# Will this change to a Trainium2 kernel pass its check?

The kernel runs 4 model parts in a row (aimv2, gmlpb, mamba370, rnnt) on the 8 cores of one Trainium2 chip. It is written with Tile and Bass and kept as a source tree under src/, which a build step joins into one file. The check builds it, runs it in the instruction-level simulator with the race detector on, and compares the outputs with a reference. The source before the change passes.

## The change

~~~diff
--- a/src/aimv2/attention.py
+++ b/src/aimv2/attention.py
@@ -10,7 +10,7 @@
 from src.common.pe import warm
 from src.common.section import behind, finished, section
 from src.gmlpb import offset
-from src.gmlpb.position import Turn, pad, permute
+from src.gmlpb.position import Turn, permute
 WEIGHTS = {1: "k", 2: "q", 3: "v"}
 FRONT = ("SQ0", "SQ1", "RT0", "SC0", "RT1", "T0", "SC1", "T1", "D0", "SQ2", "Wk", "D1", "RT2", "SC2", "k0a", "SQ3", "T2", "Wq", "RT3", "Ek0a",
          "D2", "q0a", "SC3", "SQ5", "T3", "Eq0a", "SQ4", "D3", "RT4", "SQ6", "SC4", "k0b", "SC5", "Ek0b", "T4", "SQ7", "q0b", "SQ8", "D4", "T5",
@@ -71,8 +71,6 @@
         k.pool.hold(nc.tensor)
         consts.rest(k)
         k.pool.hold(nc.gpsimd)
-        padded = pad(k, nc.gpsimd, k.pool, "recv2")
-        k.pool.hold(nc.gpsimd)
         permute(k, range(4, 8))
         permuted = k.pool.n
         s.need(nc.gpsimd, "SC9")
@@ -111,7 +109,6 @@
         finished(k, "wposT", *turned[2:])
         finished(k, "send1a", s.at["PD1"])
         finished(k, "send1b", s.at["PD2"])
-        finished(k, "recv2", (k.pool, padded))
         finished(k, ["rows", "cols", "urows", "ucols"], (vector_lane, rows), (k.dve, columns))
         finished(k, ["brows", "blhs", "spread", "h0"], (vector_lane, rows), (k.act, spread), (k.pe, counts[3]))
         finished(k, ["xo_0", "xo_1"], (own_lane, own))
--- a/src/aimv2/dense.py
+++ b/src/aimv2/dense.py
@@ -3,11 +3,12 @@
 from src.aimv2.project import Own
 from src.common import vectors
 from src.common.dims import ACT, GELU, LN_EXP, SILU
-from src.common.section import finished, section
+from src.common.section import behind as ending, finished, section
 from src.gmlpb import dense_in
 from src.gmlpb.loads import constants
-from src.gmlpb.position import Turn, pad
+from src.gmlpb.position import Turn
 from src.mamba370 import weights
+EARLY = 3
 ISSUE = {1: "down01", 2: "win1", 4: "win2", 5: "down10"}
 def dense(k):
     nc = k.nc
@@ -34,8 +35,6 @@
         for _ in range(2):
             copied = turn.copy(nc.scalar, k.act)
         def behind(g):
-            if g == 0:
-                pad(k, nc.vector, k.dve, "wposT")
             if g in ISSUE:
                 k.stream.issue(ISSUE[g])
             if g == 1:
@@ -47,6 +46,7 @@
         k.act(nc.scalar.activation(k["hf"][:], k["spread"][:, vectors.A_LOG], ACT.Exp))
         copied[0].hold(nc.tensor, copied[1])
         k.dve.hold(nc.tensor, ready[-2])
+        weights.tap_diagonals(k)
         pieces = [(k.bank[6], slice(0, 384)), (k.bank[4], slice(384, 512))]
         counts = [first_sums(k, 0, bank, cols=cols, late=(gate_up.GROUPS[-1][0], ready[-1])) for bank, cols in pieces]
         k.io[0].hold(nc.tensor, rows)
@@ -66,14 +66,19 @@
         counts = dense_in.first_half(k, banks)
         k.act.hold(nc.tensor, done[1])
         turn.tiles(seconds[0:2], 2)
-        sums = gate_up.later(k, 0, (k.bank[6], k.bank[4]))
+        pairs = (k.bank[6], k.bank[4]), seconds[0:2]
+        sums = gate_up.later(k, 0, pairs[0])
+        k.pe.hold(nc.sync, sums[1])
+        k.stream.issue("wout1")
         gelued = list(dense_in.gelu_first(k, counts, banks))
         for _ in range(2):
             turned = turn.copy(nc.vector, k.dve)
-        end = gate_up.later_out(k, 0, (k.bank[6], k.bank[4]), sums)
+        turned[0].hold(nc.tensor, turned[1])
+        gate_up.later(k, 1, pairs[1], 0, EARLY)
+        end = gate_up.later_out(k, 0, pairs[0], sums)
         finished(k, "wposT", turned)
         for b, c in zip((0, 3, 1, 2), [done[2], *gelued]):
             finished(k, f"bank{b}", (k.act, c))
-        finished(k, ["bank4", "bank6"], (k.dve, end))
-        finished(k, ["bank5", "bank7"], turned)
+        finished(k, ["bank4", "bank6", "hid"], (k.dve, end))
+        ending(k)
 
--- a/src/aimv2/gate_up.py
+++ b/src/aimv2/gate_up.py
@@ -31,8 +31,10 @@
     return counts
 def ahead(k, g, pair):
     _sums(k, pair, AHEAD[g], LAST, OWN, False)
-def later(k, g, pair):
-    return _sums(k, pair, LATER[g], LAST, D)
+def later(k, g, pair, lo=0, hi=None):
+    f0, cnt = LATER[g]
+    hi = cnt if hi is None else hi
+    return _sums(k, [p[:, D * lo:] for p in pair], (f0 + lo, hi - lo), LAST, D)
 def _tokens(g, bank):
     return bank[:, 0:D * LATER[g][1]].rearrange("p (i t) -> p i t", t=D)
 def later_tanh(k, g, bank, count):
--- a/src/gmlpb/config.py
+++ b/src/gmlpb/config.py
@@ -1,6 +1,7 @@
 T, DIM, HALF, OURS = 768, 512, 1536, 192
 TILES = 12
 U_GROUPS = [(0, 5), (5, 5), (10, 2)]
+RUN, RUNS = 16, 6
 def features(t):
     return [(OURS * t, 128)] if t < 8 else [(2 * OURS * (t - 8) + 128 + OURS * i, 64) for i in range(2)]
 def parts(q):
--- a/src/gmlpb/dense_out.py
+++ b/src/gmlpb/dense_out.py
@@ -3,16 +3,17 @@
 from src.common.dims import ABC, ALU, LN_EXP
 from src.common.pe import Feed, warm
 from src.common.section import behind, finished, section
+from src.gmlpb.spatial import FIRST
 from src.mamba370.own import norm_in, turned
 from src.rnnt import drive, loop
 def dense_out(k):
     nc, pe, dve = k.nc, k.pe, k.dve
     with section(k, "gmlpb_out"):
         nc.scalar.preload_act_table_set(LN_EXP)
-        prod, y = k["prod"], k["y1"]
+        prod, y, out = k["prod"], k["y1"], k.bank[4]
         u, row = k["uT"], slice(96, 97)
         k.stream.ready(nc.tensor, "wout0", "wout1")
-        nc.tensor.matmul(k.bank[5][0:ABC, :], k["ones"][row, 0:ABC], k["brow"][row, 0:512], start=True, stop=False)
+        nc.tensor.matmul(out[0:ABC, :], k["ones"][row, 0:ABC], k["brow"][row, 0:512], start=True, stop=False)
         for g in range(3):
             tiles = slice(4 * g, 4 * g + 4)
             if g < 2:
@@ -25,34 +26,34 @@
                 dve.hold(nc.sync)
                 k.stream.issue("down11")
             for t in range(4 * g, 4 * g + 4):
-                mm = nc.tensor.matmul(k.bank[5][0:ABC, :], prod[:, t, :], k[f"wout{t // 6}"][:, t % 6, :], start=False, stop=t == 11)
+                mm = nc.tensor.matmul(out[0:ABC, :], prod[:, t, :], k[f"wout{t // 6}"][:, t % 6, :], start=False, stop=t == 11)
         c = pe(mm)
-        multiplied = gate_up.later_mul(k, 1, (k.bank[0], k.bank[3]))
-        finished(k, "hid", (dve, multiplied))
         for h in range(2):
             k.stream.release(f"wout{h}", pe, c)
         pe.hold(nc.vector, c)
-        added = dve(nc.vector.tensor_tensor(y[:], k.bank[5][0:ABC, :], k["y0_0"][:, 0:512], ALU.add))
+        added = dve(nc.vector.tensor_tensor(y[:], out[0:ABC, :], k["y0_0"][:, 0:512], ALU.add))
         finished(k, "y1", (dve, added))
         k.first.take(5)
-        dve.hold(nc.tensor, multiplied)
-        rest = Feed(rest_sums(k, k.bank[0], 0, 4))
-        rest.take()
-        sent = norm_in(k, added, k.bank[6])
+        sent = norm_in(k, added, k.bank[0])
         finished(k, "send4", (dve, sent))
         copied = turned(k, added, k.bank[1])
         finished(k, "y1T", (k.act, copied))
+        multiplied = gate_up.later_mul(k, 1, (k.bank[5], k.bank[7]))
+        finished(k, "hid", (dve, multiplied))
         k.first.drain()
         summed = pe.n
-        first_part(k, k.bank[7], summed)
+        dve.hold(nc.vector, multiplied)
+        first_part(k, k.bank[FIRST], summed)
         loop.first(k, k.bank[3])
         drive.bias_columns(k)
+        dve.hold(nc.tensor, multiplied)
+        rest = Feed(rest_sums(k, k.bank[2], 0, 2))
         rest.drain()
         summed = pe.n
-        last = warm(k, k.bank[4], 2)
+        last = warm(k, k.bank[4], 1)
         k.pool(nc.gpsimd.memset(k["pre"][:, :, 0:4], 0.0))
-        rest_out(k, k.bank[0], summed, "x1_1")
-        finished(k, ["bank0", "bank1", "bank3", "bank5", "bank6", "bank7"], (pe, summed), (dve, dve.n), (k.act, copied))
+        rest_out(k, k.bank[2], summed, "x1_1")
+        finished(k, [f"bank{b}" for b in (0, 1, 2, 3, 5, FIRST, 7)], (pe, summed), (dve, dve.n), (k.act, copied))
         finished(k, "bank4", (pe, last))
         behind(k)
 
--- a/src/gmlpb/plan.py
+++ b/src/gmlpb/plan.py
@@ -1,13 +1,13 @@
 from src.common.arena import CONST, EXTRA, RECV
 from src.common.arena import WORK as W
 from src.common.dims import ABC, BF16, CORES, F32
-from src.gmlpb.config import DIM, HALF, T, TILES
+from src.gmlpb.config import DIM, HALF, OURS, RUN, RUNS, T, TILES
 WPP = [W + 12352, W + 13888, W + 16640, W + 18176, *(EXTRA + 1536 * i for i in range(4))]
 PLAN = {
-    **{f"wpp{i}": (WPP[i], [ABC, CORES, ABC], BF16) for i in range(8)},
+    **{f"wpp{i}": (WPP[i], [ABC, RUNS, CORES * RUN], BF16) for i in range(8)},
     "y1": (W + 15552, [ABC, DIM], BF16),
-    "wposT": (W + 20480, [128, CORES, T], BF16),
-    "goff": (W + 41728, [128, 2, T], F32),
+    "wposT": (W + 20480, [128, RUNS, T], BF16),
+    "goff": (W + 29696, [128, 2, T], BF16),
     "wsum": (CONST + 4448, [ABC, CORES], F32),
     "wdiag": (W + 51200, [ABC + 1, CORES, ABC], BF16),
     "brow": (W + 47872, [128, HALF], BF16),
@@ -20,7 +20,7 @@
     "prod": (W + 55968, [128, TILES, ABC], BF16),
     "gvn": (W + 59040, [ABC, HALF], BF16),
     "uT": (W + 62112, [128, TILES, ABC], BF16),
-    "recv2": (RECV + 2560, [128, CORES, 192], BF16),
+    "recv2": (RECV + 2560, [128, RUNS, OURS], BF16),
     "recv3_0": (RECV + 5632, [128, CORES, ABC], BF16),
     "recv3_1": (RECV + 7168, [128, CORES, ABC], BF16),
 }
--- a/src/gmlpb/position.py
+++ b/src/gmlpb/position.py
@@ -1,15 +1,16 @@
-from src.common.dims import A, AB, ABC, BF16
-def pad(k, engine, lane, name):
-    return lane(engine.memset(k[name][ABC:128], 0.0))
+from src.common.dims import ABC, BF16
+from src.gmlpb.config import RUN, RUNS
 def permute(k, tiles):
-    g = k.nc.gpsimd
+    g, copy = k.nc.gpsimd, k.nc.gpsimd.tensor_copy
     for t in tiles:
         name = f"wp{t // 4}"
         k.stream.ready(g, name)
-        src, out = k[name][:, t % 4, :], k[f"wpp{t}"]
-        g.tensor_copy(out[:, :, 0:A].rearrange("p c (i j) -> p c i j", i=10), src[:, 0:480].rearrange("p (i c j) -> p c i j", i=10, c=8))
-        g.tensor_copy(out[:, :, A:AB], src[:, 480:512].rearrange("p (c r) -> p c r", c=8))
-        c = k.pool(g.tensor_copy(out[:, :, AB:ABC], src[:, 512:768].rearrange("p (c r) -> p c r", c=8)))
+        src, out = k[name][:, t % 4, :], k[f"wpp{t}"][:].rearrange("p q (c t) -> p q c t", t=RUN)
+        last = src[:, 512:768].rearrange("p (c r) -> p c r", c=8)
+        copy(out[:, :, :, 0:10], src[:, 0:480].rearrange("p (i c j) -> p j c i", i=10, c=8))
+        copy(out[:, 0:4, :, 10], src[:, 480:512].rearrange("p (c r) -> p r c", c=8))
+        copy(out[:, 4:6, :, 10], last[:, :, 0:2].rearrange("p c r -> p r c"))
+        c = k.pool(copy(out[:, :, :, 11:16], last[:, :, 2:32].rearrange("p c (t q) -> p q c t", q=RUNS)))
         if t % 4 == 3:
             k.stream.release(name, k.pool, c)
 class Turn:
@@ -18,14 +19,14 @@
     def tiles(self, banks, first):
         k = self.k
         for t, bank in enumerate(banks, first):
-            ps = bank[:].bitcast(BF16)[0:ABC, 0:768].rearrange("p (c t) -> p c t", c=8)
-            for c in range(8):
-                last = k.nc.tensor.transpose(ps[:, c], k[f"wpp{t}"][:, c, :], k["ident"][0:ABC, 0:ABC])
+            ps = bank[:].bitcast(BF16)[:, 0:RUNS * ABC].rearrange("p (q t) -> p q t", q=RUNS)
+            for q in range(RUNS):
+                last = k.nc.tensor.transpose(ps[:, q], k[f"wpp{t}"][:, q, :], k["ident"][0:ABC, 0:ABC])
             self.open.append((t, ps, k.pe(last)))
     def copy(self, engine, lane):
         k = self.k
         t, ps, count = self.open.pop(0)
         k.pe.hold(engine, count)
         copy = engine.copy if engine is k.nc.scalar else engine.tensor_copy
-        return lane, lane(copy(k["wposT"][0:ABC, :, ABC * t:ABC * t + ABC], ps))
+        return lane, lane(copy(k["wposT"][:, :, ABC * t:ABC * t + ABC], ps))
 
--- a/src/gmlpb/spatial.py
+++ b/src/gmlpb/spatial.py
@@ -1,41 +1,35 @@
 from src.aimv2 import gate_up
+from src.aimv2.dense import EARLY
 from src.aimv2.down import first_pieces
 from src.common.dims import ALU
 from src.common.pe import Feed
 from src.common.section import behind, finished, section
-from src.gmlpb.config import parts
-from src.mamba370.weights import tap_diagonals
+from src.gmlpb.config import RUNS, parts
 BANKS = (0, 3, 1, 2)
+FIRST = 6
 def spatial(k):
     nc, pe = k.nc, k.pe
     with section(k, "gmlpb_spatial"):
         recv, wposT = k["recv2"], k["wposT"]
-        copied, started = [], False
+        copied = []
         for q in range(2):
             for th in range(2):
                 ps = k.bank[BANKS[2 * q + th]]
-                for c in range(8):
+                for r in range(RUNS):
                     for rows, cols in parts(q):
-                        mm = nc.tensor.matmul(ps[rows, 0:384], recv[:, c, cols], wposT[:, c, 384 * th:384 * th + 384], start=c == 0, stop=c == 7)
-                    if not started:
-                        started = True
-                        pe.hold(nc.sync, pe(mm))
-                        k.stream.issue("wout1")
+                        mm = nc.tensor.matmul(ps[rows, 0:384], recv[:, r, cols], wposT[:, r, 384 * th:384 * th + 384], start=r == 0, stop=r == RUNS - 1)
                 pe.hold(nc.vector, pe(mm))
                 out, off = (t.rearrange("p (c t) -> p c t", c=4) for t in (ps[:, 0:384], k["goff"][:, q, 384 * th:384 * th + 384]))
                 copied.append((k.dve, k.dve(nc.vector.scalar_tensor_tensor(k[f"send3_{q}"][:, 4 * th:4 * th + 4, :], out, k["ucols"][:, 12 + q:13 + q], off, ALU.mult, ALU.add))))
         for q in range(2):
             finished(k, f"send3_{q}", copied[2 * q + 1])
-        for i in range(2, 4):
-            finished(k, f"bank{BANKS[i]}", copied[i])
+        for b, c in zip(BANKS, copied):
+            finished(k, f"bank{b}", c)
+        pair = (k.bank[5], k.bank[7])
+        sums = gate_up.later(k, 1, pair, EARLY)
+        gate_up.later_tanh(k, 1, pair[0], sums[0])
+        k.first = Feed(first_pieces(k, 1, k.bank[FIRST], 0, 16))
+        k.first.take(3)
+        finished(k, f"bank{FIRST}", (pe, sums[1]))
         behind(k)
-        k.dve.hold(nc.vector)
-        tap_diagonals(k)
-        k.dve.hold(nc.tensor, copied[1][1])
-        pair = (k.bank[0], k.bank[3])
-        sums = gate_up.later(k, 1, pair)
-        gate_up.later_tanh(k, 1, pair[0], sums[0])
-        k.first = Feed(first_pieces(k, 1, k.bank[7], 0, 16))
-        k.first.take(3)
-        finished(k, "bank7", (pe, sums[1]))
 
--- a/src/rnnt/last.py
+++ b/src/rnnt/last.py
@@ -5,11 +5,11 @@
 from src.mamba370 import own
 from src.rnnt import drive, loop, mlp
 LOADS = {0: "rup0", 2: "rup1", 3: "rdn0", 5: "rdn1"}
-REST = (1, 1, 1, 1, 1, 0, 0, 1, 1, 1)
+REST = (1, 1, 1, 1, 1, 0, 1, 1, 1, 1)
 def last(k):
     nc = k.nc
     with section(k, "last"):
-        rest = Feed(rest_sums(k, k.bank[0], 4, 22))
+        rest = Feed(rest_sums(k, k.bank[0], 2, 22))
         padded = k.pool(nc.gpsimd.memset(k["trC"][:], 0.0))
         gained = own.gained(k)
         read = first_out(k, 1, k.bank[0], count=0)
--- a/src/schedule.py
+++ b/src/schedule.py
@@ -2,8 +2,8 @@
 from src.aimv2.attention import attention
 from src.aimv2.dense import dense
 from src.common import exchange, outputs
-from src.common.dims import ABC
 from src.gmlpb import loads as gmlpb_loads
+from src.gmlpb.config import RUN
 from src.gmlpb.dense_out import dense_out
 from src.gmlpb.spatial import spatial
 from src.mamba370 import loads as mamba_loads
@@ -26,7 +26,7 @@
     turn = "R e S t -> S e R t"
     exchange.send(k, (k["recv1a"][:], k["send1a"][:], turn), (k["recv1b"][:], k["send1b"][:], turn))
     dense(k)
-    exchange.send(k, (k["recv2"][0:ABC], k["gvn"][:].rearrange("p (s f) -> p s f", s=8), "R t S f -> S t R f"))
+    exchange.send(k, (k["recv2"][:], k["gvn"][:].rearrange("p (s f) -> p s f", s=8), f"R (t q) S f -> S (R t) q f;t={RUN}"))
     spatial(k)
     exchange.send(k, *[(k[f"recv3_{q}"][:], k[f"send3_{q}"][:], "R f S t -> S f R t") for q in range(2)])
     dense_out(k)
~~~

## Review

The diff moves goff from W + 41728 to W + 29696 as BF16, and changes the shape of wposT, wpp and recv2 in src/gmlpb/plan.py. Which tiles of src/aimv2 are placed between W + 20000 and W + 52000, so that the new extents can be compared with them?

~~~text
$ grep -rnE '\(?(W|WORK|RECV|EXTRA)\b ?(\+|,)|^(WORK|EXTRA|RECV|CONST)|WORK =|RECV =|EXTRA =' src/aimv2
src/aimv2/plan.py:2:from src.common.arena import CONST, EXTRA, RECV
src/aimv2/plan.py:7:    "hT": (W, [128, 8, T], BF16),
src/aimv2/plan.py:8:    "wqkv": (W + 20480, [128, 3, 8, 128], BF16),
src/aimv2/plan.py:9:    "qT": (W + 26624, [128, T], BF16),
src/aimv2/plan.py:10:    "kT": (W + 29184, [128, T], BF16),
src/aimv2/plan.py:11:    "v": (W + 31744, [128, 10, 132], BF16),
src/aimv2/plan.py:12:    "garows": (W + 34400, [128, 8], BF16),
src/aimv2/plan.py:13:    "ga": (W + 34400 + 256, [128, 8], F32),
src/aimv2/plan.py:14:    "stats1": (W + 34688, [128, 2, 16], F32),
src/aimv2/plan.py:15:    "junk": (W + 34816, [128, DIM], BF16),
src/aimv2/plan.py:16:    "squares": (W + 31744, [128, DIM], BF16),
src/aimv2/plan.py:17:    **{f"xn{i}": (W + 36864 + 2048 * i, [128, DIM], BF16) for i in range(XN)},
src/aimv2/plan.py:18:    **{f"xt{i}": (W + 45056 + 2048 * i, [128, DIM], BF16) for i in range(TILES)},
src/aimv2/plan.py:19:    **{f"pT{i}": (W + 38912 + 1024 * i, [128, 512], BF16) for i in range(PT)},
src/aimv2/plan.py:20:    "diag": (W + 47104, [128, 4, 128], BF16),
src/aimv2/plan.py:21:    "nmb0": (W + 48128, [128, 512], BF16),
src/aimv2/plan.py:22:    "nmb1": (W + 49152, [128, 512], BF16),
src/aimv2/plan.py:23:    "mixn": (W + 50176, [128, 4, 128], BF16),
src/aimv2/plan.py:24:    "send1a": (RECV + 14848, [128, 8, ABC], BF16),
src/aimv2/plan.py:25:    "send1b": (EXTRA + 6144, [128, 8, D], BF16),
src/aimv2/plan.py:29:    "recv1a": (RECV, [128, 8, ABC], BF16),
src/aimv2/plan.py:30:    "recv1b": (RECV + 1536, [128, 8, D], BF16),
src/aimv2/plan.py:31:    "x1_0": (W, [ABC, DIM], F32),
src/aimv2/plan.py:32:    "x1_1": (W + 4096, [128, 512], F32),
src/aimv2/plan.py:33:    "h2_0": (W + 6144, [ABC, DIM], BF16),
src/aimv2/plan.py:34:    "h2_1": (W + 8192, [128, 512], BF16),
src/aimv2/plan.py:35:    "h2T": (W + 9216, [128, 8, OWN], BF16),
src/aimv2/plan.py:36:    "y0_0": (W + 12352, [ABC, DIM], BF16),
src/aimv2/plan.py:37:    "y0_1": (W + 14400, [128, 512], BF16),
src/aimv2/plan.py:38:    "stats2": (W + 15424, [128, 16], F32),
src/aimv2/plan.py:39:    "hid": (W + 32768, [128, 22, OWN], BF16),
src/aimv2/plan.py:40:    "sg0": (W + 39808, [128, 3, OWN], BF16),
src/aimv2/plan.py:41:    "sg1": (W + 40768, [128, 3, OWN], BF16),
src/aimv2/plan.py:42:    "x1p": (W + 39808, [ABC, 512], F32),
src/aimv2/plan.py:43:    "dth": (W + 15488, [128, 5, D], BF16),
src/aimv2/plan.py:44:    "dpart": (W + 39808, [128, 5, D], F32),
src/aimv2/plan.py:45:    "xo_0": (W + 59136, [ABC, DIM], BF16),
src/aimv2/plan.py:46:    "xo_1": (W + 61184, [128, 512], BF16),
~~~

In src/aimv2/plan.py the region from W + 29696 holds kT (line 10, from W + 29184) and v (line 11, from W + 31744), and hid begins at W + 32768 (line 39). The new goff has 2 * 768 * 2 = 3072 bytes and ends exactly there. Open hazards: goff over kT and v, the BF16 type of its producer, and a lost wait for hid. Where are goff, wposT, recv2, hid, dth, wdiag, wpp and tap_diagonals used?

~~~text
$ grep -rnE 'goff|wposT|recv2|"hid"|"dth"|wdiag|wpp|tap_diagonals|"gvn"|wout1|"wout' src
src/aimv2/down.py:11:        last = nc.tensor.matmul(bank[0:ABC, cols], k["hid"][:, f, 0:ABC], k[f"down{n}{f // 8}"][:, f % 8, cols], start=f == lo, stop=f == hi - 1)
src/aimv2/down.py:33:            last = nc.tensor.matmul(bank[D * n:D * n + D, :], k["hid"][:, f, ABC:ABC + D], k[f"down{n}{f // 8}"][:, f % 8, :], start=f == lo, stop=f == hi - 1)
src/aimv2/plan.py:39:    "hid": (W + 32768, [128, 22, OWN], BF16),
src/aimv2/plan.py:43:    "dth": (W + 15488, [128, 5, D], BF16),
src/aimv2/dense.py:16:        k.stream.issue("wout0")
src/aimv2/dense.py:38:                pad(k, nc.vector, k.dve, "wposT")
src/aimv2/dense.py:63:        finished(k, "gvn", (k.dve, send))
src/aimv2/dense.py:74:        finished(k, "wposT", turned)
src/aimv2/attention.py:74:        padded = pad(k, nc.gpsimd, k.pool, "recv2")
src/aimv2/attention.py:109:        finished(k, "goff", *added[2:])
src/aimv2/attention.py:110:        finished(k, ["wsum", "wdiag", "prow"], (k.pe, counts[3]))
src/aimv2/attention.py:111:        finished(k, "wposT", *turned[2:])
src/aimv2/attention.py:114:        finished(k, "recv2", (k.pool, padded))
src/aimv2/gate_up.py:41:    return k.act(k.nc.scalar.activation(k["dth"][:, 0:LATER[g][1]], _tokens(g, bank), ACT.Tanh, scale=0.5))
src/aimv2/gate_up.py:45:    k.dve(nc.vector.scalar_tensor_tensor(part, k["dth"][:, 0:cnt], 1.0, _tokens(g, pair[0]), ALU.add, ALU.mult))
src/aimv2/gate_up.py:48:    return k.dve(nc.vector.scalar_tensor_tensor(k["hid"][:, f0:f0 + cnt, ABC:OWN], part, 0.5, _tokens(g, pair[1]), ALU.mult, ALU.mult))
src/aimv2/gate_up.py:53:    nc, act, dve, hid = k.nc, k.act, k.dve, k["hid"]
src/schedule.py:29:    exchange.send(k, (k["recv2"][0:ABC], k["gvn"][:].rearrange("p (s f) -> p s f", s=8), "R t S f -> S t R f"))
src/gmlpb/dense_in.py:47:    return k.dve(k.nc.vector.tensor_scalar(k["gvn"][:], k["gv"][:], st[:, 0:1], st[:, 2:3], ALU.subtract, ALU.mult))
src/gmlpb/plan.py:7:    **{f"wpp{i}": (WPP[i], [ABC, CORES, ABC], BF16) for i in range(8)},
src/gmlpb/plan.py:9:    "wposT": (W + 20480, [128, CORES, T], BF16),
src/gmlpb/plan.py:10:    "goff": (W + 41728, [128, 2, T], F32),
src/gmlpb/plan.py:12:    "wdiag": (W + 51200, [ABC + 1, CORES, ABC], BF16),
src/gmlpb/plan.py:21:    "gvn": (W + 59040, [ABC, HALF], BF16),
src/gmlpb/plan.py:23:    "recv2": (RECV + 2560, [128, CORES, 192], BF16),
src/gmlpb/dense_out.py:14:        k.stream.ready(nc.tensor, "wout0", "wout1")
src/gmlpb/dense_out.py:28:                mm = nc.tensor.matmul(k.bank[5][0:ABC, :], prod[:, t, :], k[f"wout{t // 6}"][:, t % 6, :], start=False, stop=t == 11)
src/gmlpb/dense_out.py:31:        finished(k, "hid", (dve, multiplied))
src/gmlpb/dense_out.py:33:            k.stream.release(f"wout{h}", pe, c)
src/gmlpb/offset.py:10:    g, d, copy = k.nc.gpsimd, k["wdiag"], k.nc.gpsimd.tensor_copy
src/gmlpb/offset.py:23:        last = k.nc.tensor.matmul(bank[rows, 0:384], k["spread"][0:ABC + 1, B_S][:, cols], k["wdiag"][:, 4 * th:4 * th + 4, :], start=True, stop=True)
src/gmlpb/offset.py:29:    return lane, lane(copy(k["goff"][:, q, 384 * th:384 * th + 384], bank[:, 0:384]))
src/gmlpb/loads.py:25:W_OUT = [(f"wout{h}", [128, 6, DIM], _w_out(h)) for h in range(2)]
src/gmlpb/position.py:9:        src, out = k[name][:, t % 4, :], k[f"wpp{t}"]
src/gmlpb/position.py:23:                last = k.nc.tensor.transpose(ps[:, c], k[f"wpp{t}"][:, c, :], k["ident"][0:ABC, 0:ABC])
src/gmlpb/position.py:30:        return lane, lane(copy(k["wposT"][0:ABC, :, ABC * t:ABC * t + ABC], ps))
src/gmlpb/spatial.py:7:from src.mamba370.weights import tap_diagonals
src/gmlpb/spatial.py:12:        recv, wposT = k["recv2"], k["wposT"]
src/gmlpb/spatial.py:19:                        mm = nc.tensor.matmul(ps[rows, 0:384], recv[:, c, cols], wposT[:, c, 384 * th:384 * th + 384], start=c == 0, stop=c == 7)
src/gmlpb/spatial.py:23:                        k.stream.issue("wout1")
(43 lines in all)
~~~

src/aimv2/plan.py line 43 places dth at W + 15488 as [128, 5, D] BF16, and the diff leaves y1 at W + 15552; the diff moves later_mul, which reads dth at src/aimv2/gate_up.py line 45, behind the write of y1. Named hazard: y1 over a live dth. goff and hid stay open. How many groups does LATER[1] have, and what do later, later_mul and later_out wait on?

~~~text
$ cat -n src/aimv2/gate_up.py | sed -n '1,75p'
1	from src.common.dims import ABC, ACT, ALU, D, OWN
2	from src.common.lanes import Ring
3	AHEAD = [(0, 3), (3, 3)]
4	WHOLE = [(6, 2), (8, 2), (10, 2)]
5	PART = [(12, 5), (17, 5)]
6	GROUPS = AHEAD + WHOLE + PART
7	LATER = PART
8	FIRST, LAST, ALL = (0, ABC), (ABC, D), (0, OWN)
9	def _weight(k, which, f):
10	    if f < 20:
11	        name = f"{('gate', 'up')[which]}{f // 4}"
12	        return name, k[name][:, :, 128 * (f % 4):128 * (f % 4) + 128]
13	    return "gu5", k["gu5"][:, which, :, 128 * (f - 20):128 * (f - 20) + 128]
14	def _sums(k, pair, tiles, tokens, width, free=True):
15	    (f0, cnt), (t0, n) = tiles, tokens
16	    for f in range(f0, f0 + cnt):
17	        counts = []
18	        for which in range(2):
19	            name, w = _weight(k, which, f)
20	            k.stream.ready(k.nc.tensor, name)
21	            at = width * (f - f0) + (t0 if width == OWN else 0)
22	            for kt in range(8):
23	                last = k.nc.tensor.matmul(pair[which][:, at:at + n], w[:, kt, :], k["h2T"][:, kt, t0:t0 + n], start=kt == 0, stop=kt == 7)
24	            if f == f0 + cnt - 1 or f % 4 == 3:
25	                counts.append(k.pe(last))
26	        if free and (f % 4 == 3 or f == 21):
27	            for m in ("gate", "up") if f < 20 else ():
28	                k.stream.release(f"{m}{f // 4}", k.pe, k.pe.n)
29	            if f == 21:
30	                k.stream.release("gu5", k.pe, k.pe.n)
31	    return counts
32	def ahead(k, g, pair):
33	    _sums(k, pair, AHEAD[g], LAST, OWN, False)
34	def later(k, g, pair):
35	    return _sums(k, pair, LATER[g], LAST, D)
36	def _tokens(g, bank):
37	    return bank[:, 0:D * LATER[g][1]].rearrange("p (i t) -> p i t", t=D)
38	def later_tanh(k, g, bank, count):
39	    k.pe.hold(k.nc.scalar, count)
40	    k.dve.hold(k.nc.scalar)
41	    return k.act(k.nc.scalar.activation(k["dth"][:, 0:LATER[g][1]], _tokens(g, bank), ACT.Tanh, scale=0.5))
42	def later_mul(k, g, pair, count=0):
43	    nc, (f0, cnt) = k.nc, LATER[g]
44	    part = k["dpart"][:, 0:cnt]
45	    k.dve(nc.vector.scalar_tensor_tensor(part, k["dth"][:, 0:cnt], 1.0, _tokens(g, pair[0]), ALU.add, ALU.mult))
46	    k.pe.hold(nc.vector, count)
47	    k.dve.hold(nc.vector)
48	    return k.dve(nc.vector.scalar_tensor_tensor(k["hid"][:, f0:f0 + cnt, ABC:OWN], part, 0.5, _tokens(g, pair[1]), ALU.mult, ALU.mult))
49	def later_out(k, g, pair, counts):
50	    k.act.hold(k.nc.vector, later_tanh(k, g, pair[0], counts[0]))
51	    return later_mul(k, g, pair, counts[1])
52	def gate_up(k, ready, behind):
53	    nc, act, dve, hid = k.nc, k.act, k.dve, k["hid"]
54	    banks = Ring([(k.bank[2 * i], k.bank[2 * i + 1]) for i in range(2)])
55	    for lane, c in ready:
56	        lane.hold(nc.tensor, c)
57	    sg_read = {}
58	    for g, (f0, cnt) in enumerate(GROUPS):
59	        pair = banks.take(nc.tensor)
60	        tokens, width = (FIRST, OWN) if g < 2 else (ALL, OWN) if g < 5 else (FIRST, ABC)
61	        read = _sums(k, pair, (f0, cnt), tokens, width, g < 5)
62	        sg = k[f"sg{g % 2}"][:].rearrange("p i t -> p (i t)")[:, 0:width * cnt].rearrange("p (i t) -> p i t", t=width)
63	        view = [p[:, 0:width * cnt].rearrange("p (i t) -> p i t", t=width) for p in pair]
64	        k.pe.hold(nc.scalar, read[0])
65	        if g >= 2:
66	            dve.hold(nc.scalar, sg_read[g - 2])
67	        c = act(nc.scalar.activation(sg, view[0], ACT.Silu))
68	        act.hold(nc.vector, c)
69	        k.pe.hold(nc.vector, read[1])
70	        sg_read[g] = dve(nc.vector.tensor_tensor(hid[:, f0:f0 + cnt, 0:width], sg, view[1], ALU.mult))
71	        banks.give((act, c), (dve, sg_read[g]))
72	        behind(g)
73	    return [sg_read[g] for g in range(len(GROUPS))]
~~~

The bytes of dth depend on D. What is the value of D, and where are the functions that place tiles and declare their lives?

~~~text
$ grep -rnE '^(A|AB|ABC|D|OWN|CORES)\b.*=|\bD, |ABC, .*=|"y1"|"goff"|def (section|finished|behind|__getitem__|arena|place|tile)|PLAN\b|\.tile\(' src
src/main.py:2:from src.aimv2.plan import PLAN as AIMV2
src/main.py:3:from src.common.consts import PLAN as CONSTS
src/main.py:6:from src.common.vectors import PLAN as VECTORS
src/main.py:7:from src.gmlpb.plan import PLAN as GMLPB
src/main.py:8:from src.mamba370.plan import PLAN as MAMBA
src/main.py:9:from src.rnnt.plan import PLAN as RNNT
src/main.py:23:def tile_stack_aimv2_gmlpb_mamba370_rnnt_kernel(tc, ins, outs):
src/aimv2/down.py:11:        last = nc.tensor.matmul(bank[0:ABC, cols], k["hid"][:, f, 0:ABC], k[f"down{n}{f // 8}"][:, f % 8, cols], start=f == lo, stop=f == hi - 1)
src/aimv2/down.py:33:            last = nc.tensor.matmul(bank[D * n:D * n + D, :], k["hid"][:, f, ABC:ABC + D], k[f"down{n}{f // 8}"][:, f % 8, :], start=f == lo, stop=f == hi - 1)
src/aimv2/project.py:14:                last = nc.tensor.matmul(k.bank[2][D * n:D * n + D, :], k["recv1b"][:, h, :], k[f"wo{h // 4}"][:, h % 4, 512 * n:512 * n + 512], start=h == 0, stop=h == 7)
src/aimv2/project.py:21:            last = nc.tensor.matmul(k.bank[n][0:ABC, :], k["recv1a"][:, h, :], k[f"wo{h // 4}"][:, h % 4, cols], start=h == 0, stop=h == 7)
src/aimv2/plan.py:4:from src.common.dims import ABC, BF16, D, F32, OWN
src/aimv2/plan.py:6:PLAN = {
src/aimv2/dense.py:36:        def behind(g):
src/aimv2/attention.py:109:        finished(k, "goff", *added[2:])
src/aimv2/loads.py:27:        lane.dma(nc.gpsimd.dma_start(out=d[D * n:D * n + D, :], in_=x[768:1280, 512 * n:512 * n + 512][bass.ds(pid * D, D), :]))
src/aimv2/attend.py:66:    def place(self, b):
src/aimv2/gate_up.py:1:from src.common.dims import ABC, ACT, ALU, D, OWN
src/common/section.py:3:def section(k, name):
src/common/section.py:18:def finished(k, names, *at):
src/common/section.py:25:def behind(k):
src/common/kit.py:7:    def __getitem__(self, b):
src/common/kit.py:26:    def place(self, name, offset, shape, dtype=BF16):
src/common/kit.py:31:    def __getitem__(self, name):
src/common/outputs.py:2:from src.common.dims import A, AB, ABC, B, BF16, C, CORES, D, SEQ
src/common/outputs.py:7:    return [(a, t[0:A, :]), (b, t[A:AB, :])] + ([(c, t[AB:ABC, :])] if n == ABC else [])
src/common/outputs.py:9:    part = lambda n: lambda g: lambda rank: g[D * rank:D * rank + D, 512 * n:512 * n + 512]
src/common/outputs.py:10:    return [(part(n), t[D * n:D * n + D, :]) for n in range(2)]
src/common/outputs.py:27:        return gather(k, ("y1_all", 768, 512, _tokens(k["y1"], ABC)))
src/common/arena.py:18:    def place(self, name, offset, shape, dtype=BF16):
src/common/dims.py:4:CORES = 8
src/common/dims.py:7:A, B, C, D = 60, 4, 32, 64
src/common/dims.py:8:AB, ABC, OWN = A + B, A + B + C, A + B + C + D
src/common/consts.py:3:PLAN = {
src/common/vectors.py:9:PLAN = {
src/common/exchange.py:3:CORES = [list(range(8))]
src/gmlpb/dense_in.py:24:        k.nc.tensor.matmul(banks[j][0:ABC, :], k["ones"][32:33, 0:ABC], k["brow"][32:33, 512 * j:512 * j + 512], start=True, stop=False)
src/gmlpb/dense_in.py:34:            last = nc.tensor.matmul(ps[0:ABC, :], k["ghT"][:, kt, :], k[name][:, kt, c0:c0 + n], start=False, stop=kt == 3)
src/gmlpb/plan.py:6:PLAN = {
src/gmlpb/plan.py:8:    "y1": (W + 15552, [ABC, DIM], BF16),
(56 lines in all)
~~~

src/common/dims.py line 7 gives D = 64, and gate_up.py line 5 gives LATER[1] = (17, 5), so dth holds 5 * 64 * 2 = 640 bytes, W + 15488 to W + 16128, and y1 begins inside it at W + 15552. goff and hid remain open. From the hit on place in src/common/arena.py: how does it treat two names on overlapping bytes?

~~~text
$ cat -n src/common/arena.py | sed -n '1,70p'
1	from concourse import mybir
2	from src.common.dims import BF16, F32
3	KB = 1024
4	TOTAL = 206 * KB
5	CONST = 0
6	RECV = 6 * KB
7	WORK = 22 * KB
8	RING = 86 * KB
9	SLOT = 8 * KB
10	SLOTS = 14
11	EXTRA = RING + SLOT * SLOTS
12	class Arena:
13	    def __init__(self, nc):
14	        self.nc = nc
15	        self.slab = nc.alloc_sbuf_tensor("arena", [128, TOTAL], mybir.dt.uint8)
16	        self.base = 16512
17	        self.bank = [nc.alloc_psum_tensor(f"bank{b}", [128, 512], F32) for b in range(8)]
18	    def place(self, name, offset, shape, dtype=BF16):
19	        return self.nc.alloc_sbuf_tensor_at(name, list(shape), dtype, offset=self.base + offset)
~~~

section, finished and behind are defined at src/common/section.py lines 3, 18 and 25. What do they register, and does any of them add a wait between a read of dth and the write of y1?

~~~text
$ cat -n src/common/section.py | sed -n '1,50p'
1	from contextlib import contextmanager
2	@contextmanager
3	def section(k, name):
4	    for lane in k.lanes:
5	        lane.restart()
6	    k.stream.restart()
7	    k.used, k.early, done = {}, {}, {}
8	    with k.tc.tile_critical(name=name, done=done):
9	        yield
10	        ends = [(lane, lane.n) for lane in k.lanes if lane.n and lane not in k.loose]
11	        for tensor_name, tensor in k.used.items():
12	            for lane, count in k.early.get(tensor_name, ends):
13	                done.setdefault((lane.sem, count), []).append(tensor[:])
14	        for lane in k.lanes:
15	            if lane.n:
16	                done.setdefault((lane.sem, lane.n), [])
17	    k.used = None
18	def finished(k, names, *at):
19	    last = {}
20	    for lane, count in at:
21	        last[lane] = max(count, last.get(lane, 0))
22	    at = tuple(last.items())
23	    for n in [names] if isinstance(names, str) else names:
24	        k.early[n] = at
25	def behind(k):
26	    t = k["scrap"]
27	    k.dve(k.nc.vector.memset(t[0:1, 0:1], 0.0))
28	    k.act(k.nc.scalar.copy(t[32:33, 0:1], k["eps"][32:33, :]))
29	    if k.pool.n:
30	        k.pool.hold(k.nc.gpsimd)
31	        k.pool(k.nc.gpsimd.memset(t[64:65, 0:1], 0.0))
~~~

src/gmlpb/dense_out.py holds the old order of the multiplications and of the write of y1. Which lines stand between the start of the section and the write of y1 in the source before the change?

~~~text
$ cat -n src/gmlpb/dense_out.py | sed -n '1,60p'
1	from src.aimv2 import gate_up
2	from src.aimv2.down import first_part, rest_out, rest_sums
3	from src.common.dims import ABC, ALU, LN_EXP
4	from src.common.pe import Feed, warm
5	from src.common.section import behind, finished, section
6	from src.mamba370.own import norm_in, turned
7	from src.rnnt import drive, loop
8	def dense_out(k):
9	    nc, pe, dve = k.nc, k.pe, k.dve
10	    with section(k, "gmlpb_out"):
11	        nc.scalar.preload_act_table_set(LN_EXP)
12	        prod, y = k["prod"], k["y1"]
13	        u, row = k["uT"], slice(96, 97)
14	        k.stream.ready(nc.tensor, "wout0", "wout1")
15	        nc.tensor.matmul(k.bank[5][0:ABC, :], k["ones"][row, 0:ABC], k["brow"][row, 0:512], start=True, stop=False)
16	        for g in range(3):
17	            tiles = slice(4 * g, 4 * g + 4)
18	            if g < 2:
19	                dve.hold(nc.tensor, dve(nc.vector.tensor_tensor(prod[:, tiles], k["recv3_0"][:, tiles], u[:, tiles], ALU.mult)))
20	            else:
21	                for i in range(2):
22	                    half = slice(64 * i, 64 * i + 64)
23	                    dve.hold(nc.tensor, dve(nc.vector.tensor_tensor(prod[half, tiles], k["recv3_1"][half].rearrange("p (j i) t -> p i j t", i=2)[:, i], u[half, tiles], ALU.mult)))
24	            if g == 0:
25	                dve.hold(nc.sync)
26	                k.stream.issue("down11")
27	            for t in range(4 * g, 4 * g + 4):
28	                mm = nc.tensor.matmul(k.bank[5][0:ABC, :], prod[:, t, :], k[f"wout{t // 6}"][:, t % 6, :], start=False, stop=t == 11)
29	        c = pe(mm)
30	        multiplied = gate_up.later_mul(k, 1, (k.bank[0], k.bank[3]))
31	        finished(k, "hid", (dve, multiplied))
32	        for h in range(2):
33	            k.stream.release(f"wout{h}", pe, c)
34	        pe.hold(nc.vector, c)
35	        added = dve(nc.vector.tensor_tensor(y[:], k.bank[5][0:ABC, :], k["y0_0"][:, 0:512], ALU.add))
36	        finished(k, "y1", (dve, added))
37	        k.first.take(5)
38	        dve.hold(nc.tensor, multiplied)
39	        rest = Feed(rest_sums(k, k.bank[0], 0, 4))
40	        rest.take()
41	        sent = norm_in(k, added, k.bank[6])
42	        finished(k, "send4", (dve, sent))
43	        copied = turned(k, added, k.bank[1])
44	        finished(k, "y1T", (k.act, copied))
45	        k.first.drain()
46	        summed = pe.n
47	        first_part(k, k.bank[7], summed)
48	        loop.first(k, k.bank[3])
49	        drive.bias_columns(k)
50	        rest.drain()
51	        summed = pe.n
52	        last = warm(k, k.bank[4], 2)
53	        k.pool(nc.gpsimd.memset(k["pre"][:, :, 0:4], 0.0))
54	        rest_out(k, k.bank[0], summed, "x1_1")
55	        finished(k, ["bank0", "bank1", "bank3", "bank5", "bank6", "bank7"], (pe, summed), (dve, dve.n), (k.act, copied))
56	        finished(k, "bank4", (pe, last))
57	        behind(k)
~~~

src/common/arena.py lines 18 to 19 place names at fixed offsets without an overlap check, section.py adds no wait between the accesses to dth and y1 (its one hold, line 30 in behind, is on nc.gpsimd, and dense_out calls behind at its end), and dense_out.py line 30 read dth before line 35 wrote y1. The diff reverses that. For goff over kT and v: at which point of the attention section is goff written, and what precedes it?

~~~text
$ cat -n src/aimv2/attention.py | sed -n '52,116p'
52	                 "M": scores.rows, "R": scores.reduce, "CL": scores.close, "CP": scores.spread, "CN": scores.spread_out,
53	                 "S": attend.score, "B": attend.bias, "X": attend.weights, "P": attend.product, "WS": lambda t: offset.row_sum(k, s, t), "NA": attend.normalize, "PL": attend.turn, "PD": attend.place}
54	        def run(names):
55	            for name in names:
56	                if name in ("Wk", "Wq"):
57	                    heads.scale(name[1], w[name[1]], nc.vector, k.dve)
58	                elif name[0] in "kq":
59	                    heads.project(name)
60	                elif name[0:2] in ("Ek", "Eq"):
61	                    heads.project_out(name[1:])
62	                else:
63	                    kind = name.rstrip("0123456789_")
64	                    steps[kind](*[int(n) for n in name[len(kind):].split("_")])
65	        pid = nc.gpsimd.partition_id()
66	        rows = vectors.load(k, vector_lane, pid)
67	        run(FRONT)
68	        s.need(nc.gpsimd, "SQ7")
69	        k.pool.hold(nc.gpsimd)
70	        k.pool(nc.gpsimd.memset(k["v"][:, :, 128:129], 1.0))
71	        k.pool.hold(nc.tensor)
72	        consts.rest(k)
73	        k.pool.hold(nc.gpsimd)
74	        padded = pad(k, nc.gpsimd, k.pool, "recv2")
75	        k.pool.hold(nc.gpsimd)
76	        permute(k, range(4, 8))
77	        permuted = k.pool.n
78	        s.need(nc.gpsimd, "SC9")
79	        own = own_rows(k, own_lane, pid)
80	        run(BACK[:-2])
81	        turn, (first, *banks) = Turn(k), k.bank[0:4]
82	        k.pool.hold(nc.tensor, permuted)
83	        vector_lane.hold(nc.tensor, rows)
84	        spread = vectors.spread_out(k, first, vectors.spread(k, first))
85	        turn.tiles(banks[0:1], 4)
86	        run(BACK[-2:])
87	        turn.tiles(banks[1:3], 5)
88	        left = k.pe.n
89	        k.act.hold(nc.tensor, spread)
90	        turn.tiles([first], 7)
91	        s.need(nc.gpsimd, "V9", "q2")
92	        permute(k, range(4))
93	        vector_lane.hold(nc.gpsimd, rows)
94	        k.pool.hold(nc.tensor, offset.diagonal(k, s))
95	        k.pe.hold(nc.sync, left)
96	        k.stream.issue("gu5")
97	        s.need(nc.tensor, "PD2", "NA2")
98	        engines = ((nc.vector, k.dve), (nc.scalar, k.act))
99	        banks = k.bank[4:8]
100	        counts = [offset.product(k, i, bank) for i, bank in enumerate(banks)]
101	        turned = [turn.copy(*at) for at in engines * 2]
102	        added = [offset.product_out(k, i, bank, counts[i], *engines[i % 2]) for i, bank in enumerate(banks)]
103	        for lane, c in turned[0:2]:
104	            lane.hold(nc.tensor, c)
105	        columns = vectors.turn(k, k.bank[1:3])
106	        lane, c = turned[2]
107	        lane.hold(nc.tensor, c)
108	        warm(k, k.bank[3], 5)
109	        finished(k, "goff", *added[2:])
110	        finished(k, ["wsum", "wdiag", "prow"], (k.pe, counts[3]))
111	        finished(k, "wposT", *turned[2:])
112	        finished(k, "send1a", s.at["PD1"])
113	        finished(k, "send1b", s.at["PD2"])
114	        finished(k, "recv2", (k.pool, padded))
115	        finished(k, ["rows", "cols", "urows", "ucols"], (vector_lane, rows), (k.dve, columns))
116	        finished(k, ["brows", "blhs", "spread", "h0"], (vector_lane, rows), (k.act, spread), (k.pe, counts[3]))
~~~

The new write of y1 and the later read of dth are both issued on nc.vector. From the norm_in call in dense_out.py line 41: which holds and vector instructions does norm_in in src/mamba370/own.py place between them, so that a race report or a read of foreign bytes can be told apart?

~~~text
$ grep -rnE . src/mamba370/own.py
1:from src.common.dims import AB, ACT, ALU, BF16, CORES
2:from src.common.pe import flip, flip_out, mm
3:from src.common.norms import rstd
4:from src.common.section import finished
5:from src.common.vectors import column
6:from src.mamba370.config import INNER
7:def norm_in(k, ready, bank):
8:    nc, dve, act, y, st = k.nc, k.dve, k.act, k["y1"], k["mstats"]
9:    dve.hold(nc.vector, ready)
10:    c = dve(nc.vector.scalar_tensor_tensor(k["mjunk"][:], y[0:AB, :], 1 / 512, y[0:AB, :], ALU.mult, ALU.mult, accum_out=st[0:AB, 0:1]))
11:    act.hold(nc.vector, rstd(k, st[0:AB, 1:2], st[0:AB, 0:1], [(dve, c)]))
12:    c = dve(nc.vector.tensor_scalar(k["hn"][:], y[0:AB, :], st[0:AB, 1:2], None, ALU.mult))
13:    dve.hold(nc.tensor, c)
14:    view, c = flip(k, bank, k["hn"][:], AB, 4)
15:    return flip_out(k, k["send4"][:], view, c)
16:def turned(k, ready, bank):
17:    k.dve.hold(k.nc.tensor, ready)
18:    view, c = flip(k, bank, k["y1"][0:AB, :], AB, 4)
19:    k.pe.hold(k.nc.scalar, c)
20:    return k.act(k.nc.scalar.copy(k["y1T"][:], view))
21:def gained(k):
22:    nc, out = k.nc, []
23:    for f in range(2):
24:        m = k[f"recv5_{f}"]
25:        c = k.dve(nc.vector.tensor_tensor(k["mg"][:, f], m[:], k["gfull"][:, f], ALU.mult))
26:        out.append((c, k.act(nc.scalar.activation(k["sq"][:, f], m[:], ACT.Square))))
27:    return out
28:def squares(k, ready, f, bank):
29:    k.act.hold(k.nc.tensor, ready[f][1])
30:    for c in range(CORES):
31:        last = mm(k, bank[:, 0:AB], k["ones"][:], k["sq"][:, f, c, :], f == c == 0, f == 1 and c == CORES - 1)
32:    return k.pe(last)
33:def scale(k, count, bank):
34:    return rstd(k, k["mrs"][:], bank[:, 0:AB], [(k.pe, count)], 1 / INNER)
35:def w_out(k, ready, bank):
36:    out = _tiles(bank)
37:    k.stream.ready(k.nc.tensor, "mwo0", "mwo1")
38:    for f in range(2):
39:        k.dve.hold(k.nc.tensor, ready[f][0])
40:        for c in range(CORES):
(72 lines in all)
~~~

The diff passes exchange.send a pattern with a suffix after a semicolon and issues wout1 earlier, in dense. In src/common, how do issue, ready and release in the stream choose and await a slot?

~~~text
$ grep -rnE 'def (issue|ready|release|restart|hold|send|_)|split|rearrange|wait|free|slot|turn|pop|partition' src/common
src/common/kit.py:5:    def __init__(self, k):
src/common/kit.py:7:    def __getitem__(self, b):
src/common/kit.py:9:            return [self[i] for i in range(8)[b]]
src/common/kit.py:12:        return self.k.arena.bank[b]
src/common/kit.py:14:    def __init__(self, tc, ins, outs, plans):
src/common/kit.py:21:        self.core = tc.nc.sync.partition_id()
src/common/kit.py:30:        return t
src/common/kit.py:31:    def __getitem__(self, name):
src/common/kit.py:33:            return self.place(name, *self.plan[name])
src/common/kit.py:36:        return self.kept[name]
src/common/outputs.py:3:def _tokens(t, n):
src/common/outputs.py:4:    a = lambda g: lambda rank: g[0:480, :].rearrange("(i c j) f -> c i j f", c=CORES, j=SEQ)[rank]
src/common/outputs.py:7:    return [(a, t[0:A, :]), (b, t[A:AB, :])] + ([(c, t[AB:ABC, :])] if n == ABC else [])
src/common/outputs.py:8:def _last(t):
src/common/outputs.py:10:    return [(part(n), t[D * n:D * n + D, :]) for n in range(2)]
src/common/outputs.py:11:def _halves(t):
src/common/outputs.py:12:    part = lambda j: lambda g: lambda rank: g.rearrange("(i c s) f -> c i s f", c=CORES, s=SEQ)[rank][:, :, 256 * j:256 * j + 256]
src/common/outputs.py:13:    return [(part(j), t[64 * j:64 * j + A]) for j in range(2)]
src/common/outputs.py:17:    return out
src/common/outputs.py:23:                to, fro = (t[:, c:c + cols].rearrange("(a b) f -> b a f", b=by) for t in (to, fro))
src/common/outputs.py:27:        return gather(k, ("y1_all", 768, 512, _tokens(k["y1"], ABC)))
src/common/arena.py:13:    def __init__(self, nc):
src/common/arena.py:19:        return self.nc.alloc_sbuf_tensor_at(name, list(shape), dtype, offset=self.base + offset)
src/common/dims.py:10:    return t[0:480, 0:width].rearrange("(i c j) f -> c i j f", i=STEPS, c=CORES, j=SEQ)
src/common/stream.py:5:    def __init__(self, k, loads, slots):
src/common/stream.py:7:        self.lane = [Lane(k.tc, f"slot{s}") for s in range(SLOTS + 1)]
src/common/stream.py:8:        self.slot = {load[0]: s for load, s in zip(loads, slots, strict=True)}
src/common/stream.py:9:        self.holder, self.freed = {}, set()
src/common/stream.py:13:    def restart(self):
src/common/stream.py:17:        s = self.slot[name]
src/common/stream.py:19:        assert old is None or old in self.freed, f"{name} would overwrite {old}, which is still in use"
src/common/stream.py:20:        for lane, count in self.credit.pop(s, ()):
src/common/stream.py:24:        return self.k.place(name, RING + SLOT * s, shape)
src/common/stream.py:25:    def issue(self, upto):
src/common/stream.py:27:        while upto not in self.holder.values() or self.holder[self.slot[upto]] != upto:
src/common/stream.py:29:            t, lane = self.take(k.nc.sync), self.lane[self.slot[name]]
src/common/stream.py:34:    def ready(self, engine, *names):
src/common/stream.py:37:                self.lane[self.slot[name]].hold(engine, self.arrival[name])
src/common/stream.py:38:    def release(self, name, lane, count, last=True):
src/common/stream.py:39:        s = self.slot[name]
(90 lines in all)
~~~

own.py line 9 holds nc.vector on the write of y1 at the head of norm_in, so the later read of dth is ordered after it. Attention line 102 writes goff after V9 and PD2 were awaited, beside the wposT copies; kT and v readers were not shown. The suffix and the stream remain open. In src/common/kit.py, is dth a single kept tensor, and how is its use registered?

~~~text
$ cat -n src/common/kit.py | sed -n '1,50p'
1	from src.common.arena import Arena
2	from src.common.dims import BF16
3	from src.common.lanes import Lane
4	class Banks:
5	    def __init__(self, k):
6	        self.k = k
7	    def __getitem__(self, b):
8	        if isinstance(b, slice):
9	            return [self[i] for i in range(8)[b]]
10	        if self.k.used is not None:
11	            self.k.used[f"bank{b}"] = self.k.arena.bank[b]
12	        return self.k.arena.bank[b]
13	class Kit:
14	    def __init__(self, tc, ins, outs, plans):
15	        self.tc, self.nc = tc, tc.nc
16	        self.ins, self.outs = {n: t[:] for n, t in ins.items()}, [o[:] for o in outs]
17	        self.arena = Arena(tc.nc)
18	        self.bank = Banks(self)
19	        self.plan = {n: p for plan in plans for n, p in plan.items()}
20	        self.kept, self.used = {}, None
21	        self.core = tc.nc.sync.partition_id()
22	        self.pe, self.act, self.dve, self.pool = self.engine_lanes = [Lane(tc, n) for n in ("pe", "act", "dve", "pool")]
23	        self.io = [Lane(tc, f"io{i}") for i in range(16)]
24	        self.lanes = [*self.engine_lanes, *self.io]
25	        self.loose = set(self.io)
26	    def place(self, name, offset, shape, dtype=BF16):
27	        t = self.kept[name] = self.arena.place(name, offset, shape, dtype)
28	        if self.used is not None:
29	            self.used[name] = t
30	        return t
31	    def __getitem__(self, name):
32	        if name not in self.kept:
33	            return self.place(name, *self.plan[name])
34	        if self.used is not None:
35	            self.used[name] = self.kept[name]
36	        return self.kept[name]
~~~

The hits in src/common/stream.py lines 17 to 39 show a slot with a holder, a freed set and an assertion. What does issue wait on, on nc.sync, for the earlier issue of wout1?

~~~text
$ cat -n src/common/stream.py | sed -n '1,50p'
1	from src.common.arena import RING, SLOT, SLOTS
2	from src.common.lanes import Lane
3	from src.common.section import finished
4	class Stream:
5	    def __init__(self, k, loads, slots):
6	        self.k, self.loads, self.next = k, loads, 0
7	        self.lane = [Lane(k.tc, f"slot{s}") for s in range(SLOTS + 1)]
8	        self.slot = {load[0]: s for load, s in zip(loads, slots, strict=True)}
9	        self.holder, self.freed = {}, set()
10	        self.credit, self.arrival = {}, {}
11	        k.lanes += self.lane
12	        k.loose |= set(self.lane)
13	    def restart(self):
14	        self.credit, self.arrival = {}, {}
15	    def take(self, engine):
16	        name, shape, _ = self.loads[self.next]
17	        s = self.slot[name]
18	        old = self.holder.get(s)
19	        assert old is None or old in self.freed, f"{name} would overwrite {old}, which is still in use"
20	        for lane, count in self.credit.pop(s, ()):
21	            lane.hold(engine, count)
22	        self.holder[s] = name
23	        self.next += 1
24	        return self.k.place(name, RING + SLOT * s, shape)
25	    def issue(self, upto):
26	        k = self.k
27	        while upto not in self.holder.values() or self.holder[self.slot[upto]] != upto:
28	            name, _, parts = self.loads[self.next]
29	            t, lane = self.take(k.nc.sync), self.lane[self.slot[name]]
30	            for where, src in parts(k):
31	                lane.dma(k.nc.sync.dma_start(out=t[where], in_=src))
32	            self.arrival[name] = lane.n
33	            finished(k, name, (lane, lane.n))
34	    def ready(self, engine, *names):
35	        for name in names:
36	            if name in self.arrival:
37	                self.lane[self.slot[name]].hold(engine, self.arrival[name])
38	    def release(self, name, lane, count, last=True):
39	        s = self.slot[name]
40	        arrived = [(self.lane[s], self.arrival[name])] if name in self.arrival else []
41	        finished(self.k, name, *arrived, (lane, count))
42	        if last:
43	            self.credit[s] = ((lane, count),)
44	            self.freed.add(name)
~~~

kit.py lines 26 to 36 keep a tensor at its planned offset and add no refusal for shared bytes; stream.py lines 15 to 33 make issue await the credit of the slot's old holder, but the slot of wout1 was not shown, so that stays open. Does the changed kernel read dth after y1 has overwritten it?

## Verdict

1. The change moves gate_up.later_mul in src/gmlpb/dense_out.py from before the write of y1 to after norm_in and turned.
2. Placement: src/aimv2/plan.py line 43 puts dth at W + 15488. With D = 64 (dims.py line 7) and cnt = 5 (gate_up.py line 5) it has 5 * 64 * 2 = 640 bytes and ends at W + 16128. y1 begins at W + 15552 in the gmlpb plan, inside dth, on the first 96 partitions.
3. Before: later_mul (dense_out.py line 30) read dth, and y1 was written at line 35 on the same engine.
4. Now y1 is written first, and gate_up.py line 45 then reads dth[:, 0:5], which holds y1 from byte 64 on. kit.py lines 26 to 36 and arena.py line 19 do not move or refuse either tensor. own.py line 9 holds nc.vector on the y1 write at the head of norm_in, so the access is ordered: a stale read likely, not a race.
5. goff: 29696 + 2 * 768 * 2 = 32768, where hid begins. It meets kT and v; attention.py lines 91 to 102 write it after the PD2 wait, next to the wposT copies that reached these bytes before. The readers of kT and v were not opened, so this is open.
6. The slot of the earlier wout1 issue, the handling of the exchange suffix and some users of banks 5 and 7 were not shown; open, and weighed below item 4.

Forecast: bad read.

## The check

~~~text
tile_stack_aimv2_gmlpb_mamba370_rnnt.py: 52 modules, 2279 lines
E   concourse.bass_interp.WorkerFailure: Worker process crashed during simulation: 1 (exit code 1), 2 (exit code 1), 3 (exit code 1), 4 (exit code 1), 5 (exit code 1), 6 (exit code 1), 7 (exit code 1), 8 (exit code 1)
E   Worker 1 raised RuntimeError: Attempt to read data for sbuf tensor timed_kernel/dth_2388 (id: 130) accessed memory that's potentially conflicting with
E     - timed_kernel/y1_2542 (debug: Some(OpDebugInfo(OpDebugInfoData { op_name: None, tensorizer_id: None, filename: Some("tile_stack_aimv2_gmlpb_mamba370_rnnt.py"), lineno: Some(42), bass_funcname: Some("common_arena__Arena.place"), kernel_name: Some("test_tile_stack_aimv2_gmlpb_mamba370_rnnt:timed_kernel"), 
E    [len(self.mem_ids) = 225]
E   caused by RuntimeError: in instruction I-2600: OpDebugInfo(OpDebugInfoData { op_name: None, tensorizer_id: None, filename: Some("tile_stack_aimv2_gmlpb_mamba370_rnnt.py"), lineno: Some(1143), bass_funcname: Some("aimv2_gate_up__later_mul"), kernel_name: Some("test_tile_stack_aimv2_gmlpb_mamba370_rnnt:timed_kernel"), 
E   (The other workers' errors are in this exception's `raised`, and on stderr.)
1 failed
~~~

## Finding the cause

The run stopped in later_mul on a read of dth that met bytes of y1, which is the overlap from W + 15552 named in the verdict. The old goff left W + 41728 to W + 47872. Which tiles of the gmlpb plan, now with the change, lie in or near that freed area?

~~~text
$ grep -rnE 'W \+|CONST|RECV|EXTRA' src/gmlpb/plan.py
1:from src.common.arena import CONST, EXTRA, RECV
5:WPP = [W + 12352, W + 13888, W + 16640, W + 18176, *(EXTRA + 1536 * i for i in range(4))]
8:    "y1": (W + 15552, [ABC, DIM], BF16),
9:    "wposT": (W + 20480, [128, RUNS, T], BF16),
10:    "goff": (W + 29696, [128, 2, T], BF16),
11:    "wsum": (CONST + 4448, [ABC, CORES], F32),
12:    "wdiag": (W + 51200, [ABC + 1, CORES, ABC], BF16),
13:    "brow": (W + 47872, [128, HALF], BF16),
14:    "gxn": (W + 50976, [ABC, DIM], BF16),
15:    "ghT": (W + 52000, [128, 4, ABC], BF16),
16:    "gstats": (W + 52768, [ABC, 32], F32),
17:    "gv": (W + 52896, [ABC, HALF], BF16),
18:    "send3_0": (W + 52896, [128, CORES, ABC], BF16),
19:    "send3_1": (W + 54432, [128, CORES, ABC], BF16),
20:    "prod": (W + 55968, [128, TILES, ABC], BF16),
21:    "gvn": (W + 59040, [ABC, HALF], BF16),
22:    "uT": (W + 62112, [128, TILES, ABC], BF16),
23:    "recv2": (RECV + 2560, [128, RUNS, OURS], BF16),
24:    "recv3_0": (RECV + 5632, [128, CORES, ABC], BF16),
25:    "recv3_1": (RECV + 7168, [128, CORES, ABC], BF16),
~~~

The freed area must also be clear of the mamba370 tiles while dth lives, from the dense section to dense_out. Which offsets does the mamba370 plan use?

~~~text
$ grep -rnE . src/mamba370/plan.py
1:from src.common.arena import CONST, EXTRA, RECV
2:from src.common.arena import WORK as W
3:from src.common.dims import AB, BF16, CORES, F32
4:from src.mamba370.config import DIM, T
5:PLAN = {
6:    "dtap": (W + 41856, [128, 16, 128], BF16),
7:    "dskip": (W + 45952, [128, 2, 128], BF16),
8:    "hn": (W + 16896, [AB, 512], BF16),
9:    "mjunk": (W + 17920, [AB, 512], BF16),
10:    "send4": (W + 18944, [128, 4, AB], BF16),
11:    "mstats": (W + 64896, [128, 8], F32),
12:    "recv4": (RECV + 8704, [128, CORES, 4, AB], BF16),
13:    "mhT": (W + 20448, [128, 4, T], BF16),
14:    "pre": (W + 24544, [128, 4, 516], BF16),
15:    "u": (W + 28672, [128, 4, T], BF16),
16:    "zs": (W + 9728, [128, 2, T], BF16),
17:    **{n: (CONST + 2688 + 64 * i, [128, 4, 4], F32) for i, n in enumerate(("xb", "ab", "da", "runp"))},
18:    "parts": (CONST + 3744, [128, 4, 12], BF16),
19:    "runt": (CONST + 3840, [128, 4, 4], F32),
20:    "run3": (W + 47872, [12, T], BF16),
21:    "runc": (W + 51968, [128, 4, 4], F32),
22:    "dtc": (W + 52032, [128, 4, 4], F32),
23:    "vd": (W + 52096, [128, 4, 4, 64], BF16),
24:    "gt": (W + 54144, [128, 1280], BF16),
25:    "fd0": (W + 56704, [128, 1280], BF16),
26:    "fd1": (W + 16896, [128, 1280], BF16),
27:    "lt0": (W + 59264, [128, 1280], BF16),
28:    "lt1": (W + 61824, [128, 1280], BF16),
29:    "dg0": (W + 6144, [128, 4, 128], F32),
30:    "dg1": (W + 49920, [128, 4, 128], F32),
31:    "th0": (W, [128, T], BF16),
32:    "th1": (W + 1024, [128, T], BF16),
33:    "th2": (W + 2048, [128, T], BF16),
34:    "th3": (W + 3072, [128, T], BF16),
35:    "send5_0": (EXTRA + 6144, [128, CORES, AB], BF16),
36:    "send5_1": (EXTRA + 7168, [128, CORES, AB], BF16),
37:    "recv5_0": (RECV + 12800, [128, CORES, AB], BF16),
38:    "recv5_1": (RECV + 13824, [128, CORES, AB], BF16),
39:    "sendb_0": (W, [128, CORES, 2, AB], BF16),
40:    "sendb_1": (W + 2048, [128, CORES, 2, AB], BF16),
(52 lines in all)
~~~

The same comparison is needed for the rnnt tiles, since loop.first and drive.bias_columns run inside dense_out. Which offsets does the rnnt plan use?

~~~text
$ grep -rnE . src/rnnt/plan.py
1:from src.common.arena import CONST
2:from src.common.arena import WORK as W
3:from src.common.dims import BF16, F32, SEQ
4:from src.rnnt.config import DIM
5:PLAN = {
6:    "rbias": (W + 46464, [128, 12], BF16),
7:    "h0T": (W + 46496, [128, 4, SEQ], BF16),
8:    **{n: (W + 46560 + 96 * i, [128, 4, SEQ], F32) for i, n in enumerate(("state0", "state1", "rg", "zg", "ng", "rn", "rn2", "gap", "part"))},
9:    "trC": (W + 53536, [128, 4, 64], BF16),
10:    "bmd": (CONST + 1664, [128, DIM], BF16),
11:    "x3": (W + 54048, [128, 4, 64], F32),
12:    "rxb": (W + 55072, [128, 4, 64], BF16),
13:    "rhT": (W + 55584, [128, 4, 64], BF16),
14:    "rtmp": (W + 56096, [128, 4, 64], F32),
15:    "rhid": (W + 57120, [128, 16, 64], BF16),
16:    "y3": (W + 59168, [128, 256], BF16),
17:    "xlo": (W + 59680, [128, 4, 64], BF16),
18:    "xc": (W + 60192, [128, 4, 64], F32),
19:    "xg": (W + 61216, [128, 4, 64], F32),
20:    "xsq": (W + 62240, [128, 4, 64], BF16),
21:    "xrs": (W + 62752, [128, 64], F32),
22:}
~~~

The grep showed that dtap and dskip fill W + 41856 to W + 46464 and the rnnt tiles follow, so the freed goff area has no gap of 640 bytes outside the placed tiles; sharing bytes with the rnnt tiles was not weighed. wpp3 ends at W + 18176 + 1536 = 19712, and mhT begins at W + 20448. Do the mamba370 entries not shown use W + 19712 to W + 20352?

~~~text
$ cat -n src/mamba370/plan.py | sed -n '40,52p'
40	    "sendb_1": (W + 2048, [128, CORES, 2, AB], BF16),
41	    "recvb_0": (RECV, [128, CORES, 2, AB], BF16),
42	    "recvb_1": (RECV + 2048, [128, CORES, 2, AB], BF16),
43	    "gfull": (W + 20480, [128, 2, CORES, AB], BF16),
44	    "mg": (W + 24576, [128, 2, CORES, AB], BF16),
45	    "sq": (W + 26624, [128, 2, CORES, AB], BF16),
46	    "y2": (W + 22528, [AB, DIM], BF16),
47	    "y1T": (W + 19712, [128, 4, AB], BF16),
48	    "mrs": (W + 6144, [128, AB], F32),
49	    "mpart": (W + 6400, [128, 4, AB], F32),
50	    "y2T0": (W + 7424, [128, 4, AB], BF16),
51	    "y2T1": (W + 8192, [128, 4, AB], BF16),
52	}
~~~

The plans of vectors and consts and the names placed outside the plans were not shown. Do any of them lie in the work area near W + 19712?

~~~text
$ grep -rnE '\bW \+|WORK|\(W,|\.place\(|EXTRA \+|CONST \+' src/common
src/common/kit.py:27:        t = self.kept[name] = self.arena.place(name, offset, shape, dtype)
src/common/kit.py:33:            return self.place(name, *self.plan[name])
src/common/arena.py:7:WORK = 22 * KB
src/common/stream.py:24:        return self.k.place(name, RING + SLOT * s, shape)
src/common/consts.py:5:    "ones": (CONST + 256, [128, 128], BF16),
src/common/consts.py:6:    "causal": (CONST + 512, [128, 128], BF16),
src/common/consts.py:7:    "eps": (CONST + 2944, [128, 1], F32),
src/common/consts.py:8:    "fold": (CONST + 2976, [128, 128], F32),
src/common/consts.py:9:    "scrap": (CONST + 5184, [128, 1], F32),
src/common/consts.py:10:    "causalf": (CONST + 5504, [128, 128], F32),
src/common/consts.py:11:    "onef": (CONST + 6016, [128, 1], F32),
src/common/consts.py:12:    "heads": (CONST + 6048, [12, 4], BF16),
src/common/vectors.py:10:    "rows": (CONST + 3488, [ROWS, 128], BF16),
src/common/vectors.py:11:    "cols": (CONST + 768, [128, ROWS], F32),
src/common/vectors.py:12:    "urows": (CONST + 4032, [14, 128], BF16),
src/common/vectors.py:13:    "ucols": (CONST + 4384, [128, 14], F32),
src/common/vectors.py:16:    "spread": (CONST + 4672, [128, 202], BF16),
src/common/vectors.py:18:    "hf": (CONST + 4352, [128, 4], F32),
src/common/vectors.py:19:    "h0": (CONST + 1664, [SEQ, 512], BF16),
src/common/vectors.py:20:    "ghalf": (CONST + 4640, [128, 4], F32),
~~~

The bytes below W + 20480 belong to hT in the aimv2 plan. In which lines is hT used, so that its life can be compared with dth in dense and later?

~~~text
$ grep -rnE '"hT"|"dth"|"y1"|later_mul|later_tanh|later_out|\bT, |alloc_sbuf|"mhT"|WORK' src
src/aimv2/norm.py:41:        out, ps = k["hT"][:, :, 128 * i:128 * i + 128], k.bank[i % 2][:].bitcast(BF16).rearrange("p (k n) -> p k n", k=8)
src/aimv2/config.py:2:T, DIM, SCALE = 1280, 1024, 0.088388348
src/aimv2/plan.py:1:from src.aimv2.config import DIM, T, TILES
src/aimv2/plan.py:3:from src.common.arena import WORK as W
src/aimv2/plan.py:7:    "hT": (W, [128, 8, T], BF16),
src/aimv2/plan.py:43:    "dth": (W + 15488, [128, 5, D], BF16),
src/aimv2/dense.py:78:        end = gate_up.later_out(k, 0, pairs[0], sums)
src/aimv2/qkv.py:23:            last = nc.tensor.matmul(k.bank[BANK[name]][:, 0:n], k["wqkv"][:, "qkv".index(name[0]), kt, :], k["hT"][:, kt, c0:c0 + n], start=kt == 0, stop=kt == 7)
src/aimv2/qkv.py:36:            last = nc.tensor.matmul(bank[:, at:at + 128], k["hT"][:, kt, 128 * i:128 * i + 128], k["wqkv"][:, 2, kt, :], start=kt == 0, stop=kt == 7)
src/aimv2/gate_up.py:40:def later_tanh(k, g, bank, count):
src/aimv2/gate_up.py:43:    return k.act(k.nc.scalar.activation(k["dth"][:, 0:LATER[g][1]], _tokens(g, bank), ACT.Tanh, scale=0.5))
src/aimv2/gate_up.py:44:def later_mul(k, g, pair, count=0):
src/aimv2/gate_up.py:47:    k.dve(nc.vector.scalar_tensor_tensor(part, k["dth"][:, 0:cnt], 1.0, _tokens(g, pair[0]), ALU.add, ALU.mult))
src/aimv2/gate_up.py:51:def later_out(k, g, pair, counts):
src/aimv2/gate_up.py:52:    k.act.hold(k.nc.vector, later_tanh(k, g, pair[0], counts[0]))
src/aimv2/gate_up.py:53:    return later_mul(k, g, pair, counts[1])
src/common/outputs.py:27:        return gather(k, ("y1_all", 768, 512, _tokens(k["y1"], ABC)))
src/common/arena.py:7:WORK = 22 * KB
src/common/arena.py:15:        self.slab = nc.alloc_sbuf_tensor("arena", [128, TOTAL], mybir.dt.uint8)
src/common/arena.py:19:        return self.nc.alloc_sbuf_tensor_at(name, list(shape), dtype, offset=self.base + offset)
src/gmlpb/config.py:1:T, DIM, HALF, OURS = 768, 512, 1536, 192
src/gmlpb/plan.py:2:from src.common.arena import WORK as W
src/gmlpb/plan.py:4:from src.gmlpb.config import DIM, HALF, OURS, RUN, RUNS, T, TILES
src/gmlpb/plan.py:8:    "y1": (W + 15552, [ABC, DIM], BF16),
src/gmlpb/dense_out.py:13:        prod, y, out = k["prod"], k["y1"], k.bank[4]
src/gmlpb/dense_out.py:35:        finished(k, "y1", (dve, added))
src/gmlpb/dense_out.py:41:        multiplied = gate_up.later_mul(k, 1, (k.bank[5], k.bank[7]))
src/gmlpb/spatial.py:30:        gate_up.later_tanh(k, 1, pair[0], sums[0])
src/mamba370/config.py:1:T, DIM, INNER, HEADS, HEAD = 512, 1024, 2048, 4, 64
src/mamba370/project.py:9:    nc, recv, hT = k.nc, k["recv4"], k["mhT"]
src/mamba370/plan.py:2:from src.common.arena import WORK as W
src/mamba370/plan.py:13:    "mhT": (W + 20448, [128, 4, T], BF16),
src/mamba370/steps.py:13:            last = nc.tensor.matmul(bank[:, 4 * r:4 * r + 4], k["mhT"][:, kt, 128 * r:128 * r + 128], k["wf"][:, kt, DT:DT + 4], start=kt == 0, stop=kt == 3)
src/mamba370/own.py:8:    nc, dve, act, y, st = k.nc, k.dve, k.act, k["y1"], k["mstats"]
src/mamba370/own.py:18:    view, c = flip(k, bank, k["y1"][0:AB, :], AB, 4)
src/rnnt/plan.py:2:from src.common.arena import WORK as W
~~~

mamba370 line 47 puts y1T at W + 19712, and turned writes it before later_mul, so that area is ruled out. hT, placed from W by aimv2 line 7, is used in norm.py and qkv.py. h2_0 at W + 6144 has 2048 bytes. Who uses h2_0, h2_1, dg0, mrs and mpart, and ghT?

~~~text
$ grep -rnE '"?h2_|"h2T"|dg[0-9{]|"mrs"|"mpart"|"ghT"|"y2T|x1_0|x1_\{' src
src/aimv2/down.py:20:    finished(k, ["x1_0", "x1p"], (k.dve, k.dve(k.nc.vector.tensor_tensor(k["x1p"][:], bank[0:ABC, :], k["x1_0"][:, 512:1024], ALU.add))))
src/aimv2/down.py:24:    x = k["x1p"][:, cols] if n else k["x1_0"][:, place]
src/aimv2/project.py:17:        self.squared = k.act(nc.scalar.activation(k["h2_1"][:], k["x1_1"][:], ACT.Square, scale=1 / 32, accum_out=st[:, 4:5]))
src/aimv2/project.py:24:        k.dve.hold(nc.scalar, k.dve(nc.vector.tensor_tensor(k["x1_0"][:, cols], k.bank[n][0:ABC, :], k["xo_0"][:, cols], ALU.add)))
src/aimv2/project.py:25:        k.act(nc.scalar.activation(k["h2_0"][:, cols], k["x1_0"][:, cols], ACT.Square, scale=1 / 32, accum_out=st[0:ABC, n:n + 1]))
src/aimv2/project.py:35:        self.last_scaled = k.dve(nc.vector.tensor_scalar(k["h2_1"][:], k["x1_1"][:], st[:, 5:6], None, ALU.mult))
src/aimv2/project.py:39:        view, c = flip(k, bank, k["h2_1"][:], 128, 4)
src/aimv2/project.py:44:            last = nc.vector.tensor_tensor(k["h2T"][:, tiles, ABC:ABC + D], view[:, :, D * n:D * n + D], gain[:, tiles].unsqueeze(2).to_broadcast([128, 4, D]), ALU.mult)
src/aimv2/project.py:54:            self.scaled.append(dve(nc.vector.tensor_scalar(k["h2_0"][:, cols], k["x1_0"][:, cols], st[0:ABC, 3:4], None, ALU.mult)))
src/aimv2/project.py:60:            view, c = flip(k, banks[n], k["h2_0"][:, 512 * n:512 * n + 512], ABC, 4)
src/aimv2/project.py:63:                last = engine.tensor_tensor(k["h2T"][:, 4:8, 0:ABC], view, gain[:, 4:8].unsqueeze(2).to_broadcast([128, 4, ABC]), ALU.mult)
src/aimv2/project.py:66:                    last = engine.activation(k["h2T"][:, t, 0:ABC], view[:, t], ACT.Copy, scale=gain[:, t:t + 1])
src/aimv2/plan.py:31:    "x1_0": (W, [ABC, DIM], F32),
src/aimv2/plan.py:33:    "h2_0": (W + 6144, [ABC, DIM], BF16),
src/aimv2/plan.py:34:    "h2_1": (W + 8192, [128, 512], BF16),
src/aimv2/plan.py:35:    "h2T": (W + 9216, [128, 8, OWN], BF16),
src/aimv2/gate_up.py:23:                last = k.nc.tensor.matmul(pair[which][:, at:at + n], w[:, kt, :], k["h2T"][:, kt, t0:t0 + n], start=kt == 0, stop=kt == 7)
src/gmlpb/dense_in.py:21:    return flip_out(k, k["ghT"][:], view, c, column(k, "gmlpb_g_a0", 8))
src/gmlpb/dense_in.py:34:            last = nc.tensor.matmul(ps[0:ABC, :], k["ghT"][:, kt, :], k[name][:, kt, c0:c0 + n], start=False, stop=kt == 3)
src/gmlpb/dense_in.py:57:                    last = nc.tensor.matmul(banks[g][lo:lo + n, ABC * i:ABC * i + ABC], k[name][:, kt, c0:c0 + n], k["ghT"][:, kt, :], start=kt == 0, stop=kt == 3)
src/gmlpb/plan.py:15:    "ghT": (W + 52000, [128, 4, ABC], BF16),
src/mamba370/mix.py:15:        s.mark(f"M{h}", k.dve, k.nc.vector.tensor_tensor(k[f"dg{h % 2}"][:], bank, k["runt"][:, :, h].unsqueeze(2).to_broadcast([128, 4, 128]), ALU.min))
src/mamba370/mix.py:20:            last = k.nc.scalar.activation(k[f"fd{h % 2}"][:, 128 * a:128 * a + 128], k[f"dg{h % 2}"][:, a, :], ACT.Exp, bias=rc[:, a, h:h + 1])
src/mamba370/plan.py:29:    "dg0": (W + 6144, [128, 4, 128], F32),
src/mamba370/plan.py:30:    "dg1": (W + 49920, [128, 4, 128], F32),
src/mamba370/plan.py:48:    "mrs": (W + 6144, [128, AB], F32),
src/mamba370/plan.py:49:    "mpart": (W + 6400, [128, 4, AB], F32),
src/mamba370/plan.py:50:    "y2T0": (W + 7424, [128, 4, AB], BF16),
src/mamba370/plan.py:51:    "y2T1": (W + 8192, [128, 4, AB], BF16),
src/mamba370/own.py:34:    return rstd(k, k["mrs"][:], bank[:, 0:AB], [(k.pe, count)], 1 / INNER)
src/mamba370/own.py:58:    nc, dve, part = k.nc, k.dve, k["mpart"]
src/mamba370/own.py:61:    dve(nc.vector.tensor_tensor(part[:], _tiles(bank), k["mrs"][:].unsqueeze(1).to_broadcast([128, 4, AB]), ALU.mult))
src/rnnt/drive.py:14:    nc, pe, xT = k.nc, k.pe, k["y2T0"]
src/rnnt/last.py:26:        ready = own.add(k, scale, k.bank[2], summed, "y2T0")
src/rnnt/last.py:35:                at["rows"] = own.rows(k, at.get("second", ready), k.bank[2], f"y2T{i // 7}")
src/rnnt/last.py:48:                at["second"] = own.add(k, scale, k.bank[1], at["sums"], "y2T1")
src/rnnt/mlp.py:16:    mm(k, _input(k), k["ident"][:], k["y2T0"][:], True)
~~~

The place of each section decides whether h2_0 is dead while dth is alive. In which order does the dense section build h2, its transposes and the two later groups?

~~~text
$ cat -n src/aimv2/dense.py | sed -n '12,84p'
12	ISSUE = {1: "down01", 2: "win1", 4: "win2", 5: "down10"}
13	def dense(k):
14	    nc = k.nc
15	    with section(k, "aimv2_dense"):
16	        own, turn = Own(k), Turn(k)
17	        k.stream.issue("wout0")
18	        rows = constants(k, k.io[0])
19	        own.last_sums()
20	        own.sums(0)
21	        own.last_root()
22	        c = own.sums(1)
23	        k.pe.hold(nc.sync, c)
24	        k.stream.issue("wpg")
25	        ready = [own.last_turn(k.bank[6])]
26	        own.root()
27	        turn.tiles(k.bank[4:6], 0)
28	        for lane, c in ready:
29	            lane.hold(nc.tensor, c)
30	        gate_up.ahead(k, 0, (k.bank[0], k.bank[1]))
31	        ready += own.turn((k.bank[7], k.bank[6]))
32	        gate_up.ahead(k, 1, (k.bank[2], k.bank[3]))
33	        k.stream.take(nc.vector)
34	        nc.scalar.preload_act_table_set(SILU)
35	        for _ in range(2):
36	            copied = turn.copy(nc.scalar, k.act)
37	        def behind(g):
38	            if g in ISSUE:
39	                k.stream.issue(ISSUE[g])
40	            if g == 1:
41	                weights.halves(k)
42	            if 2 <= g <= 4:
43	                weights.fold(k, g - 2)
44	        ready = gate_up.gate_up(k, ready, behind)
45	        nc.scalar.preload_act_table_set(LN_EXP)
46	        k.act(nc.scalar.activation(k["hf"][:], k["spread"][:, vectors.A_LOG], ACT.Exp))
47	        copied[0].hold(nc.tensor, copied[1])
48	        k.dve.hold(nc.tensor, ready[-2])
49	        weights.tap_diagonals(k)
50	        pieces = [(k.bank[6], slice(0, 384)), (k.bank[4], slice(384, 512))]
51	        counts = [first_sums(k, 0, bank, cols=cols, late=(gate_up.GROUPS[-1][0], ready[-1])) for bank, cols in pieces]
52	        k.io[0].hold(nc.tensor, rows)
53	        k.io[0].hold(nc.vector, rows)
54	        seconds = [k.bank[b] for b in (5, 7, 0)]
55	        dense_in.open_second(k, seconds)
56	        ready = dense_in.norm_in(k, [(lambda i=i, p=p: first_out(k, 0, *p, counts[i]), p[1]) for i, p in enumerate(pieces)], k.bank[4])
57	        nc.scalar.preload_act_table_set(GELU)
58	        done = dense_in.second_half(k, ready, seconds)
59	        nc.scalar.preload_act_table_set(LN_EXP)
60	        c = dense_in.norm_second(k, done)
61	        ready = dense_in.rstd_second(k, c)
62	        send = dense_in.scale_second(k, ready)
63	        finished(k, "gvn", (k.dve, send))
64	        nc.scalar.preload_act_table_set(GELU)
65	        banks = [k.bank[b] for b in (3, 1, 2)]
66	        counts = dense_in.first_half(k, banks)
67	        k.act.hold(nc.tensor, done[1])
68	        turn.tiles(seconds[0:2], 2)
69	        pairs = (k.bank[6], k.bank[4]), seconds[0:2]
70	        sums = gate_up.later(k, 0, pairs[0])
71	        k.pe.hold(nc.sync, sums[1])
72	        k.stream.issue("wout1")
73	        gelued = list(dense_in.gelu_first(k, counts, banks))
74	        for _ in range(2):
75	            turned = turn.copy(nc.vector, k.dve)
76	        turned[0].hold(nc.tensor, turned[1])
77	        gate_up.later(k, 1, pairs[1], 0, EARLY)
78	        end = gate_up.later_out(k, 0, pairs[0], sums)
79	        finished(k, "wposT", turned)
80	        for b, c in zip((0, 3, 1, 2), [done[2], *gelued]):
81	            finished(k, f"bank{b}", (k.act, c))
82	        finished(k, ["bank4", "bank6", "hid"], (k.dve, end))
83	        ending(k)
~~~

The order of the sections also decides whether the mamba tiles at W + 6144 come after dense_out. In which order does the schedule call them?

~~~text
$ cat -n src/schedule.py | sed -n '15,60p'
15	         *mamba_loads.W_OUT[:2], *rnnt_loads.GATES[2:], *rnnt_loads.GATES[:2], *rnnt_loads.DENSE]
16	SLOT = [*range(14), 1,
17	        0, 14, 2, 3,
18	        4, 5, 6,
19	        7, 0, 2,
20	        8, 10, 9,
21	        0, 11, 13, 12,
22	        2, 7, 1, 14,
23	        10, 3, 13, 12, 0]
24	def run(k):
25	    attention(k)
26	    turn = "R e S t -> S e R t"
27	    exchange.send(k, (k["recv1a"][:], k["send1a"][:], turn), (k["recv1b"][:], k["send1b"][:], turn))
28	    dense(k)
29	    exchange.send(k, (k["recv2"][:], k["gvn"][:].rearrange("p (s f) -> p s f", s=8), f"R (t q) S f -> S (R t) q f;t={RUN}"))
30	    spatial(k)
31	    exchange.send(k, *[(k[f"recv3_{q}"][:], k[f"send3_{q}"][:], "R f S t -> S f R t") for q in range(2)])
32	    dense_out(k)
33	    exchange.send(k, (k["recv4"][:], k["send4"][:], "R p q l -> S p R q l"))
34	    arrived = k.nc.gpsimd.tensor_copy(k["ghalf"][0:1, 0:1], k["recv4"][0:1, 0, 0, 0:1])
35	    early = outputs.gather_early(k, arrived)
36	    sequence(k)
37	    exchange.send(k, *[(k[f"recv5_{f}"][:], k[f"send5_{f}"][:], "R p S l -> S p R l") for f in range(2)])
38	    arrived = k.nc.gpsimd.tensor_copy(k["ghalf"][0:1, 1:2], k["recv5_1"][0:1, 0, 0:1])
39	    with k.tc.issue_after(arrived.ins):
40	        exchange.send(k, *[(k[f"recvb_{i}"][:], k[f"sendb_{i}"][:], "R p S q l -> S p R q l") for i in range(2)])
41	    outputs.store_early(k, *early)
42	    last(k)
43	    outputs.late(k, arrived)
~~~

dense.py lines 16 to 31 turn h2 into h2T before line 70 starts the later groups, and project.py holds the writers and readers of h2_0. mix.py, own.py and schedule.py lines 32 to 42 show dg0, mrs and mpart in code that likely runs only after dense_out. Does dth at W + 6144 pass the check?

The message names later_mul reading dth where y1 was last written. src/aimv2/plan.py line 43 places dth at W + 15488; five groups of D = 64 BF16 values take 640 bytes, to W + 16128. y1 lies from W + 15552, so 576 bytes are shared. spatial fills dth with the tanh of the second later group, and dense_out reads it in later_mul. Before the change later_mul stood ahead of the write of y1 on the same engine. The change moved it to dense_out.py line 41, behind the write of y1, norm_in and turned, but left dth under y1. Moving dth onto the bytes of h2_0, whose last reader in src/ is the flip in project.py line 60, keeps the new order.

~~~diff
--- a/src/aimv2/plan.py
+++ b/src/aimv2/plan.py
@@ -40,7 +40,7 @@
     "sg0": (W + 39808, [128, 3, OWN], BF16),
     "sg1": (W + 40768, [128, 3, OWN], BF16),
     "x1p": (W + 39808, [ABC, 512], F32),
-    "dth": (W + 15488, [128, 5, D], BF16),
+    "dth": (W + 6144, [128, 5, D], BF16),
     "dpart": (W + 39808, [128, 5, D], F32),
     "xo_0": (W + 59136, [ABC, DIM], BF16),
     "xo_1": (W + 61184, [128, 512], BF16),
~~~

The read of dth in later_mul should find its own bytes, since W + 6144 to W + 6784 lies in h2_0, which is dead by then, and clear of x1_1, which ends at W + 6144. The check likely passes; the suffix of the exchange and banks 5 and 7 were not examined.

~~~text
tile_stack_aimv2_gmlpb_mamba370_rnnt.py: 52 modules, 2279 lines
Relative error of output 0 in the simulator: 3.594e-03
Relative error of output 1 in the simulator: 5.526e-03
Relative error of output 2 in the simulator: 7.375e-03
Relative error of output 3 in the simulator: 8.583e-03
1 passed
~~~

## Why

src/aimv2/plan.py placed dth at W + 15488 with 640 bytes per partition, and src/gmlpb/plan.py places y1 at W + 15552, so the two tiles shared bytes. spatial fills dth through later_tanh. Before the change, src/gmlpb/dense_out.py called later_mul, which reads dth, ahead of the write of y1; the change calls it after that write. The changed kernel stopped in later_mul on a read of dth potentially conflicting with y1. With dth moved to W + 6144 as the one edit and the new order kept, the check passed, which bears out that the overlap under the new order was the cause. In these runs, reading dth after the write of y1 failed while they shared bytes and held once they lay apart; the earlier order held with shared bytes.

Read before the verdict: src/aimv2/gate_up.py:1-75, src/common/arena.py:1-70, src/common/section.py:1-50, src/gmlpb/dense_out.py:1-60, src/aimv2/attention.py:52-116, src/common/kit.py:1-50, src/common/stream.py:1-50.
